# Will this change to a Trainium2 kernel pass its check?

The kernel runs 3 model parts in a row (whispe, codegen350, persimmon) on the 8 cores of one Trainium2 chip. It is written with Tile and Bass and kept as a source tree under src/, which a build step joins into one file. The check builds it, runs it in the instruction-level simulator with the race detector on, and compares the outputs with a reference. The source before the change passes.

## The change

~~~diff
--- a/src/codegen350/tables.py
+++ b/src/codegen350/tables.py
@@ -1,30 +1,28 @@
 from src.common.types import BF
 SEMS = ("tb_tp", "tb_ev", "tb_mm", "tb_out")
 def pe_turn(k):
-    k.pe.wait_ge(k.s["ln_ea"], 1)
-    k.pe.wait_ge(k.s["ln_eb"], 1)
     k.pe.wait_ge(k.s["c_ld2"], 16 * 5)
-    out = k.bank[2][:].bitcast(BF)
+    out = k.bank[6][:].bitcast(BF)
     for i, name in enumerate(("cos", "sin")):
         for m in range(4):
             at = 512 * i + 128 * m
             tp = k.pe.transpose(out[0:16, at:at + 128], k.t[name][:, m], k.t["ident"][:])
     tp.then_inc(k.s["tb_tp"], 1)
-def act_turned(k):
-    k.act.wait_ge(k.s["tb_tp"], 1)
-    k.act.wait_ge(k.s["c_pool"], 12)
-    src = k.bank[2][:].bitcast(BF)
-    for i, name in enumerate(("cosT", "sinT")):
-        out = k.t[name][0:16, :].rearrange("a (p m) -> a m p", m=4)
-        k.act.copy(out, src[0:16, 512 * i:512 * i + 512].rearrange("a (m p) -> a m p", m=4)).then_inc(k.s["tb_ev"], 1)
+def act_turned(k, i):
+    if i == 0:
+        k.act.wait_ge(k.s["tb_tp"], 1)
+        k.act.wait_ge(k.s["c_pool"], 12)
+    src = k.bank[6][0:16, 256 * i:256 * i + 256].bitcast(BF)
+    out = k.t[("cosT", "sinT")[i]][0:16, :].rearrange("a (p m) -> a m p", m=4)
+    k.act.copy(out, src.rearrange("a (m p) -> a m p", m=4)).then_inc(k.s["tb_ev"], 1)
 def pe_spread(k):
     spread = k.t["spread"][:].rearrange("p h x i e -> p (h x i e)")
     k.pe.wait_ge(k.s["c_pool"], 19)
     k.pe.wait_ge(k.s["tb_ev"], 2)
-    k.pe.matmul(k.bank[2][:], spread[0:17], k.t["cosT"][0:17, :], start=True, stop=True).then_inc(k.s["tb_mm"], 1)
-    k.pe.matmul(k.bank[3][:], spread[0:16], k.t["sinT"][0:16, :], start=True, stop=True).then_inc(k.s["tb_mm"], 1)
+    k.pe.matmul(k.bank[6][:], spread[0:17], k.t["cosT"][0:17, :], start=True, stop=True).then_inc(k.s["tb_mm"], 1)
+    k.pe.matmul(k.bank[7][:], spread[0:16], k.t["sinT"][0:16, :], start=True, stop=True).then_inc(k.s["tb_mm"], 1)
 def dve_tables(k):
     for i, name in enumerate(("ctab", "stab")):
         k.dve.wait_ge(k.s["tb_mm"], i + 1)
-        k.dve.tensor_copy(k.t[name][:], k.bank[2 + i][:]).then_inc(k.s["tb_out"], 1)
+        k.dve.tensor_copy(k.t[name][:], k.bank[6 + i][:]).then_inc(k.s["tb_out"], 1)
 
--- a/src/common/consts.py
+++ b/src/common/consts.py
@@ -2,7 +2,7 @@
 from src.common.types import ALU, AX
 NEG = -(2.0 ** 100)
 LOADED = (16 * 5, 16 * 10, 16 * 5)
-BANK = (6, 3, 0)
+BANK = (6, 4, 0)
 SEMS = ("c_pool", "c_ld0", "c_ld1", "c_ld2", "c_cols", "c_vec", "c_sel")
 IDENT, FILLED, SHAPED = 2, 12, 19
 def _row(k, queue, dst, name, sem):
--- a/src/main.py
+++ b/src/main.py
@@ -37,12 +37,12 @@
         with tc.tile_critical(name="first", done=done):
             first.emit(k, loads)
             done |= ends.first(k, places)
-        for g in (0, 1):
-            f1.store(k, g)
+        f1.store(k, 0)
         done = {}
         with tc.tile_critical(name="second", done=done):
             second.emit(k, loads)
             done |= ends.second(k)
+        f1.store(k, 1)
         for j in (0, 1):
             f2.store(k, j)
         done = {}
--- a/src/persimmon/plan.py
+++ b/src/persimmon/plan.py
@@ -3,7 +3,7 @@
 PLACES = {
     "own3": Place(B, (128, 8, 32), BF, "hand3", "mlp3"),
     "nall3": Place(B + KB, (128, 8, 8, 32), BF, "hand3", "mlp3"),
-    "hT3": Place(B + 5 * KB, (128, 16, 256), BF, "mlp3", "mlp3"),
+    "hT3": Place(A + 9 * KB, (128, 16, 256), BF, "hand3", "mlp3"),
     "rl0": Place(B + 13 * KB, (128, 256), F32, "mlp3", "mlp3"),
     "rl1": Place(B + 14 * KB, (128, 256), F32, "mlp3", "mlp3"),
     "hid3": Place(B + 15 * KB, (128, 8, 2, 128), BF, "mlp3", "mlp3"),
--- a/src/persimmon/up.py
+++ b/src/persimmon/up.py
@@ -1,6 +1,7 @@
 from src.common.plan import COL
 from src.common.types import ACT, ALU
 from src.persimmon.config import HIDDEN
+BANKS = (6, 7, 4, 5)
 SEMS = ("u3_gb", "u3_mm", "u3_rl", "u3_sq")
 REMOTE = ("r_e6a", "r_e6b")
 def dve_gain(k):
@@ -13,7 +14,13 @@
             out = k.t["hT3"][:, n].rearrange("p (m r i) -> p m r i", m=2, r=8)
             k.dve.tensor_scalar(out, src, vf[:, g + n:g + n + 1], vf[:, b + n:b + n + 1], ALU.mult, ALU.add).then_inc(k.s["u3_gb"], 1)
 def pe(k, tile):
-    out = k.bank[4 + tile % 4][:, 0:256]
+    out = k.bank[BANKS[tile % 4]][:, 0:256]
+    if tile == 0:
+        k.pe.wait_ge(k.s["y0_a"], 1)
+        k.pe.wait_ge(k.s["y0_b"], 1)
+    if tile == 2:
+        k.pe.wait_ge(k.s["y1_a"], 1)
+        k.pe.wait_ge(k.s["y1_b"], 1)
     if tile >= 4:
         k.pe.wait_ge(k.s["u3_sq"], tile - 3)
     for x in range(16):
@@ -27,10 +34,10 @@
     if tile >= 2:
         k.act.wait_ge(k.s["u3_sq"], tile - 1)
     k.act.wait_ge(k.s["u3_mm"], tile + 1)
-    k.act.activation(k.t[f"rl{tile % 2}"][:], k.bank[4 + tile % 4][:, 0:256], ACT.Relu, bias=k.t["vf"][:, b:b + 1]).then_inc(k.s["u3_rl"], 1)
+    k.act.activation(k.t[f"rl{tile % 2}"][:], k.bank[BANKS[tile % 4]][:, 0:256], ACT.Relu, bias=k.t["vf"][:, b:b + 1]).then_inc(k.s["u3_rl"], 1)
 def dve_square(k, tile):
     b = COL["persimmon_b_up"] + tile
     k.dve.wait_ge(k.s["u3_rl"], tile + 1)
     out = k.t["hid3"][:, tile].rearrange("p m t -> p (m t)")
-    k.dve.scalar_tensor_tensor(out, k.bank[4 + tile % 4][:, 0:256], k.t["vf"][:, b:b + 1], k.t[f"rl{tile % 2}"][:], ALU.add, ALU.mult).then_inc(k.s["u3_sq"], 1)
+    k.dve.scalar_tensor_tensor(out, k.bank[BANKS[tile % 4]][:, 0:256], k.t["vf"][:, b:b + 1], k.t[f"rl{tile % 2}"][:], ALU.add, ALU.mult).then_inc(k.s["u3_sq"], 1)
 
--- a/src/schedule/ends.py
+++ b/src/schedule/ends.py
@@ -1,6 +1,6 @@
 from src.common import arena
 SECOND = (
-    "hid2 wd2 wo2 mixT2 part0 part1 land20 land21 land22 land23 sel ones ident bd2 y0 y10 y11 half vf own3 nall3 hT3 hid3 "
+    "hid2 wd2 wo2 mixT2 part0 part1 land20 land21 land22 land23 sel ones ident bd2 y0 y10 y11 half vf x1h x1l land14 land15 bd1 own3 nall3 hT3 hid3 "
     "lm_st lm_mv lm_ve lm_rs lm_nb lm_n wu30 wu31 wu32 wu33 rl0 rl1 wd33"
 )
 THIRD = "hid3 wd30 wd31 wd32 wd33 part0 part1 part2 part3 land30 land31 land32 land33 ones bd3 ident y11 sel y20 y21 got20 got21"
@@ -13,20 +13,21 @@
     return {(k.s[f"p{i}"], v): [k.t[f"part{i}"][:]] for i, v in values.items()}
 def first(k, places):
     t = k.t
-    done = {(k.s["end1"], 4): _all(k, places, "start", "mlp2", but=("land20", "land21", "wd33")) + [k.d["y00"][:, :], k.d["y01"][:, :]]}
+    done = {(k.s["end1"], 4): _all(k, places, "start", "mlp2", but=("land20", "land21", "wd33", "y10", "y11", "hT3")) + [k.d["y00"][:, :]]}
     done |= {(k.s["w8"], 16): [t["wu30"][:]], (k.s["w9"], 16): [t["wu31"][:]], (k.s["w0"], 64): [t["wu32"][:]], (k.s["w1"], 32): [t["wu33"][:]]}
     done |= {(k.s["w2"], 32): [t["wd30"][:]], (k.s["w3"], 32): [t["wd31"][:]], (k.s["w4"], 32): [t["wd32"][:]], (k.s["w5"], 64): [t["wo2"][:]]}
     done |= _parts(k, {0: 32, 1: 32, 2: 32, 3: 32})
-    done |= {(k.s["sent"], 16 * 10): [t["y0"][:], t["own2"][:]]}
+    done |= {(k.s["sent"], 16 * 9): [t["y0"][:], t["own2"][:]]}
     done |= {(k.s["r_hello"], 16): [t["hello"][:]]}
-    done |= {(k.s["r_y00"], 16): [k.d["y00"][:, :]], (k.s["r_y01"], 16): [k.d["y01"][:, :]]}
+    done |= {(k.s["r_y00"], 16): [k.d["y00"][:, :]]}
     return done
 def second(k):
     t = k.t
-    done = {(k.s["end2"], 4): _listed(k, SECOND, range(8)) + [k.d["y10"][:, :], k.d["y11"][:, :]]}
+    done = {(k.s["end2"], 4): _listed(k, SECOND, range(8)) + [k.d[n][:, :] for n in ("y01", "y10", "y11")]}
     done |= {(k.s["w5"], 16): [t["wd33"][:]]}
     done |= _parts(k, {0: 16, 1: 16})
-    done |= {(k.s["sent"], 16 * 4): [t["y10"][:], t["y11"][:]]}
+    done |= {(k.s["sent"], 16 * 5): [t["y0"][:], t["y10"][:], t["y11"][:]]}
+    done |= {(k.s["r_y01"], 16): [k.d["y01"][:, :]]}
     done |= {(k.s["r_y10"], 16): [k.d["y10"][:, :]], (k.s["r_y11"], 16): [k.d["y11"][:, :]]}
     return done
 def third(k):
--- a/src/schedule/first.py
+++ b/src/schedule/first.py
@@ -50,8 +50,7 @@
     k.pool.wait_ge(k.s["r_e4b"], 16)
     for q in (4, 5):
         mlp.pool_part(k, q, f"e3{q}", f"land1{q}")
-    for g in (0, 1):
-        f1.pool_collect(k, g)
+    f1.pool_collect(k, 0)
     for q in (6, 7):
         mlp.pool_part(k, q, f"e5{m2.PIECES[q][0]}", f"land2{m2.PIECES[q][0]}")
 def dve(k):
@@ -72,8 +71,8 @@
     n1.lift(k, 5)
     consts.dve_sel(k)
     q1.dve_values(k, 1)
+    consts.dve_columns(k, 1)
     a1.dve(k)
-    consts.dve_columns(k, 1)
     u0, u1 = o1.NORM
     own.dve_stats(k, u0)
     own.dve_moments(k, u0)
@@ -86,11 +85,12 @@
     own.dve_lift(k, u1)
     o1.dve_low(k, 1)
     consts.dve_columns(k, 2)
-    tb.dve_tables(k)
     for g in (0, 1):
         mlp.dve_gain(k, m1.FFN[g])
     for q in range(4):
         mlp.dve_part(k, q, m1.BANKS[q][1])
+        if q == 2:
+            tb.dve_tables(k)
     q2.dve_pads(k)
     own.dve_stats(k, HAND2)
     own.dve_moments(k, HAND2)
@@ -102,7 +102,6 @@
     for n in (0, 1):
         q2.dve_products(k, n)
     q2.dve_values(k)
-    f1.dve_rows(k)
     a2.dve(k)
     for q in (6, 7):
         mlp.dve_part(k, q, m2.PIECES[q][1][1])
@@ -126,22 +125,24 @@
     own.act_keep(k, u1)
     own.act_scale(k, u1)
     own.act_lift(k, u1)
-    tb.act_turned(k)
     for tile in range(4):
         mlp.act_gelu(k, m1.FFN[0], tile)
     for q in range(4):
         mlp.act_part(k, q, m1.BANKS[q][0])
-    for tile in range(4):
+        if q < 2:
+            tb.act_turned(k, q)
+    for tile in (0, 1):
         mlp.act_gelu(k, m1.FFN[1], tile)
     own.act_keep(k, HAND2)
     own.act_scale(k, HAND2)
     own.act_lift(k, HAND2)
+    for tile in (2, 3):
+        mlp.act_gelu(k, m1.FFN[1], tile)
     for q in (4, 5):
         mlp.act_part(k, q, m1.BANKS[q][0])
+    q2.act_values(k)
     for n in (0, 1):
         q2.act_turned(k, n)
-    q2.act_values(k)
-    f1.act_rows(k)
     a2.act(k)
     for tile in range(4):
         mlp.act_gelu(k, m2.FFN, tile)
@@ -162,24 +163,25 @@
     n1.pe_turn(k, 5)
     q1.pe(k, 1)
     q1.pe_values(k, 1)
-    warm.pe(k, 6, 0)
+    k.pe.wait_ge(k.s["q1_vv"], 1)
+    consts.pe_columns(k, 1)
     a1.pe(k)
     k.pe.wait_ge(k.s["a1_mx"], 24)
-    consts.pe_columns(k, 1)
-    o1.pe(k, 0)
+    o1.pe_open(k, 0)
+    a1.pe_last(k, 4)
     o1.pe_open(k, 1)
+    a1.pe_last(k, 5)
+    for i in (0, 1):
+        o1.pe_half(k, 0, i)
     o1.pe_half(k, 1, 0)
-    k.pe.wait_ge(k.s["c_vec"], 3)
     own.pe_turn(k, o1.NORM[0])
     o1.pe_half(k, 1, 1)
+    k.pe.wait_ge(k.s["ln_lo"], 2)
+    consts.pe_columns(k, 2)
     k.pe.wait_ge(k.s["a1_mn"], 6)
     k.pe.wait_ge(k.s["a1_lf"], 6)
     own.pe_turn(k, o1.NORM[1])
-    tb.pe_turn(k)
-    k.pe.wait_ge(k.s["ln_lo"], 2)
-    consts.pe_columns(k, 2)
-    warm.pe(k, 4, 3)
-    tb.pe_spread(k)
+    warm.pe(k, 8, 3)
     big, small = m1.FFN
     k.pe.wait_ge(k.s["ln_lo"], 4)
     k.pe.wait_ge(k.s["ln_ea"], 2)
@@ -190,26 +192,33 @@
             mlp.pe_up(k, big, tile, half)
     k.pe.wait_ge(k.s["w4"], 16)
     k.pe.wait_ge(k.s["ge"], 4)
-    k.pe.wait_ge(k.s["tb_out"], 2)
     k.pe.wait_ge(k.s["c_vec"], 4)
     for q in range(4):
         if q >= 2:
             k.pe.wait_ge(k.s["da"], q - 1)
             k.pe.wait_ge(k.s["db"], q - 1)
         mlp.pe_down(k, big, q, m1.BANKS[q])
-    for tile in range(4):
+        if q == 0:
+            tb.pe_turn(k)
+        if q == 2:
+            tb.pe_spread(k)
+    k.pe.wait_ge(k.s["tb_out"], 2)
+    f1.pe_residual(k, 0)
+    for tile in (0, 1):
         mlp.pe_up(k, small, tile)
-    f1.pe_residual(k, 0)
     f1.pe_sum(k, 0)
+    for tile in (2, 3):
+        mlp.pe_up(k, small, tile)
     k.pe.wait_ge(k.s["da"], 4)
     k.pe.wait_ge(k.s["db"], 4)
+    own.pe_turn(k, HAND2)
     k.pe.wait_ge(k.s["ge"], 8)
     mlp.pe_down(k, small, 0, m1.BANKS[4])
-    own.pe_turn(k, HAND2)
+    warm.pe(k, 3, 4)
     k.pe.wait_ge(k.s["da"], 5)
     k.pe.wait_ge(k.s["db"], 5)
     mlp.pe_down(k, small, 1, m1.BANKS[5])
-    warm.pe(k, 10, 4)
+    warm.pe(k, 3, 4)
     k.pe.wait_ge(k.s["da"], 6)
     k.pe.wait_ge(k.s["db"], 6)
     k.pe.wait_ge(k.s["w5"], 64)
@@ -220,14 +229,10 @@
     for n in (0, 1):
         q2.pe_rotate(k, n)
     q2.pe_values(k)
+    mlp.pe_up(k, m2.FFN, 1)
+    a2.pe_first_scores(k)
     k.pe.wait_ge(k.s["ln_na"], 3)
     k.pe.wait_ge(k.s["ln_nc"], 3)
-    f1.pe_residual(k, 1)
-    f1.pe_sum(k, 1)
-    mlp.pe_up(k, m2.FFN, 1)
-    a2.pe_first_scores(k)
-    k.pe.wait_ge(k.s["y0_a"], 1)
-    k.pe.wait_ge(k.s["y0_b"], 1)
     mlp.pe_up(k, m2.FFN, 2)
     a2.pe_block(k, 0)
     mlp.pe_up(k, m2.FFN, 3)
--- a/src/schedule/second.py
+++ b/src/schedule/second.py
@@ -1,15 +1,17 @@
 from src.codegen350 import finish as f2
 from src.codegen350 import mlp as m2
-from src.common import mlp, stream
+from src.common import mlp, stream, warm
 from src.common import ownnorm as own
 from src.persimmon import up as u3
 from src.schedule.common import end
+from src.whispe import finish as f1
 def pool(k):
     for q in (8, 9):
         mlp.pool_part(k, q, f"e5{m2.PIECES[q][0]}", f"land2{m2.PIECES[q][0]}")
     own.pool_rstd(k, f2.HAND3)
     own.pool_gather_halves(k, f2.HAND3, "e6", "nall3")
     k.pool.wait_ge(k.s["r_e6b"], 16)
+    f1.pool_collect(k, 1)
     for j in (1, 0):
         f2.pool_collect(k, j)
 def dve(k):
@@ -19,8 +21,9 @@
     own.dve_moments(k, f2.HAND3)
     own.dve_scale(k, f2.HAND3)
     own.dve_lift(k, f2.HAND3)
+    f1.dve_rows(k)
+    f2.dve_rows(k)
     u3.dve_gain(k)
-    f2.dve_rows(k)
     for tile in range(8):
         u3.dve_square(k, tile)
 def act(k):
@@ -29,6 +32,7 @@
     own.act_keep(k, f2.HAND3)
     own.act_scale(k, f2.HAND3)
     own.act_lift(k, f2.HAND3)
+    f1.act_rows(k)
     f2.act_rows(k)
     for tile in range(8):
         u3.act_relu(k, tile)
@@ -37,13 +41,14 @@
         m2.pe_down(k, q)
     f2.pe_residual(k, 1)
     f2.pe_sum(k, 1)
-    own.pe_turn(k, f2.HAND3)
     k.pe.wait_ge(k.s["da"], 10)
     k.pe.wait_ge(k.s["db"], 10)
+    f1.pe_residual(k, 1)
+    f1.pe_sum(k, 1)
+    own.pe_turn(k, f2.HAND3)
     f2.pe_residual(k, 0)
     f2.pe_sum(k, 0)
-    k.pe.wait_ge(k.s["y1_a"], 1)
-    k.pe.wait_ge(k.s["y1_b"], 1)
+    warm.pe(k, 8, 3)
     for tile in range(8):
         u3.pe(k, tile)
 def emit(k, loads):
--- a/src/whispe/attention.py
+++ b/src/whispe/attention.py
@@ -1,4 +1,5 @@
 from src.common import softmax as sm
+from src.common import warm
 from src.whispe.config import Attn as C
 SEMS = sm.sems(C)
 def pe(k):
@@ -6,7 +7,10 @@
     k.pe.wait_ge(k.s["q1_vv"], 2)
     k.pe.wait_ge(k.s["q1_pad"], 5)
     sm.pe_scores(k, C, 0)
+    warm.pe(k, 8, 5)
     sm.pe_scores(k, C, 1)
+    warm.pe(k, 5, 5)
+    k.pe.wait_ge(k.s["c_vec"], 3)
     for b in (0, 1, 2):
         sm.pe_rows(k, C, b)
         if b < 2:
@@ -22,9 +26,9 @@
                 sm.pe_mix(k, C, 2 * b - 1)
         if b:
             sm.pe_turn(k, C, 2 * b - 1)
-    for n in (4, 5):
-        sm.pe_mix(k, C, n)
-        sm.pe_turn(k, C, n)
+def pe_last(k, n):
+    sm.pe_mix(k, C, n)
+    sm.pe_turn(k, C, n)
 def dve(k):
     for n in (0, 1, 2, 3):
         sm.dve_max(k, C, n)
--- a/src/whispe/plan.py
+++ b/src/whispe/plan.py
@@ -30,8 +30,8 @@
         "mixR10": Place(_b + 1536, (128, 8, 64), BF, "attn1", "out1"),
         "mixR11": Place(_b + 2560, (128, 8, 32), BF, "attn1", "out1"),
         "xo": Place(_b + 3 * KB, (96, 1024), BF, "start", "out1"),
-        "x1h": Place(_b + 5 * KB, (96, 1024), BF, "out1", "hand2"),
-        "x1l": Place(_b + 7 * KB, (96, 1024), BF, "out1", "hand2"),
+        "x1h": Place(_b + 5 * KB, (96, 1024), BF, "out1", "hand3"),
+        "x1l": Place(_b + 7 * KB, (96, 1024), BF, "out1", "hand3"),
         "ln_n": Place(_b + 9 * KB, (96, 1024), BF, "out1", "hand2"),
         "own10": Place(_b + 11 * KB, (128, 8, 64), BF, "out1", "mlp1"),
         "own11": Place(_b + 12 * KB, (128, 8, 32), BF, "out1", "mlp1"),
@@ -45,6 +45,6 @@
         "ln_rs": Place(_b + 31 * KB + 128, (96, 8), F32, "out1", "hand2"),
         "ln_nb": Place(_b + 31 * KB + 160, (96, 8), F32, "out1", "hand2"),
     }
-    | {f"land1{q}": Place(_b + 32 * KB + 2 * KB * q, (128, 1024), BF, "mlp1", "hand2") for q in range(6)}
+    | {f"land1{q}": Place(_b + 32 * KB + 2 * KB * q, (128, 1024), BF, "mlp1", "hand2" if q < 4 else "hand3") for q in range(6)}
 )
 
~~~

## Review

The diff reorders f1, tables, attention and warm steps in src/schedule/first.py and moves PSUM banks in tables.py from 2 and 3 to 6 and 7. This look, taken from the hunk headers of first.py, asks what stands on the PE queue around those hunks, and which waits precede each moved step.

~~~text
$ cat -n src/schedule/first.py | sed -n '146,225p'
146	    for tile in range(4):
147	        mlp.act_gelu(k, m2.FFN, tile)
148	        sm.act_lift(k, a2.C, tile)
149	    for q in (6, 7):
150	        mlp.act_part(k, q, m2.PIECES[q][1][0])
151	def pe(k):
152	    k.pe.wait_ge(k.s["c_pool"], 12)
153	    n1.pe_turn(k, 0)
154	    consts.pe_columns(k, 0)
155	    for m in (1, 2, 3):
156	        n1.pe_turn(k, m)
157	    fold.pe(k)
158	    warm.pe(k, 2, 2)
159	    q1.pe(k, 0)
160	    n1.pe_turn(k, 4)
161	    q1.pe_values(k, 0)
162	    n1.pe_turn(k, 5)
163	    q1.pe(k, 1)
164	    q1.pe_values(k, 1)
165	    warm.pe(k, 6, 0)
166	    a1.pe(k)
167	    k.pe.wait_ge(k.s["a1_mx"], 24)
168	    consts.pe_columns(k, 1)
169	    o1.pe(k, 0)
170	    o1.pe_open(k, 1)
171	    o1.pe_half(k, 1, 0)
172	    k.pe.wait_ge(k.s["c_vec"], 3)
173	    own.pe_turn(k, o1.NORM[0])
174	    o1.pe_half(k, 1, 1)
175	    k.pe.wait_ge(k.s["a1_mn"], 6)
176	    k.pe.wait_ge(k.s["a1_lf"], 6)
177	    own.pe_turn(k, o1.NORM[1])
178	    tb.pe_turn(k)
179	    k.pe.wait_ge(k.s["ln_lo"], 2)
180	    consts.pe_columns(k, 2)
181	    warm.pe(k, 4, 3)
182	    tb.pe_spread(k)
183	    big, small = m1.FFN
184	    k.pe.wait_ge(k.s["ln_lo"], 4)
185	    k.pe.wait_ge(k.s["ln_ea"], 2)
186	    k.pe.wait_ge(k.s["ln_eb"], 2)
187	    k.pe.wait_ge(k.s["w3"], 16)
188	    for half in (0, 1):
189	        for tile in range(4):
190	            mlp.pe_up(k, big, tile, half)
191	    k.pe.wait_ge(k.s["w4"], 16)
192	    k.pe.wait_ge(k.s["ge"], 4)
193	    k.pe.wait_ge(k.s["tb_out"], 2)
194	    k.pe.wait_ge(k.s["c_vec"], 4)
195	    for q in range(4):
196	        if q >= 2:
197	            k.pe.wait_ge(k.s["da"], q - 1)
198	            k.pe.wait_ge(k.s["db"], q - 1)
199	        mlp.pe_down(k, big, q, m1.BANKS[q])
200	    for tile in range(4):
201	        mlp.pe_up(k, small, tile)
202	    f1.pe_residual(k, 0)
203	    f1.pe_sum(k, 0)
204	    k.pe.wait_ge(k.s["da"], 4)
205	    k.pe.wait_ge(k.s["db"], 4)
206	    k.pe.wait_ge(k.s["ge"], 8)
207	    mlp.pe_down(k, small, 0, m1.BANKS[4])
208	    own.pe_turn(k, HAND2)
209	    k.pe.wait_ge(k.s["da"], 5)
210	    k.pe.wait_ge(k.s["db"], 5)
211	    mlp.pe_down(k, small, 1, m1.BANKS[5])
212	    warm.pe(k, 10, 4)
213	    k.pe.wait_ge(k.s["da"], 6)
214	    k.pe.wait_ge(k.s["db"], 6)
215	    k.pe.wait_ge(k.s["w5"], 64)
216	    for half in (0, 1):
217	        q2.pe(k, half)
218	    k.pe.wait_ge(k.s["w6"], 16)
219	    mlp.pe_up(k, m2.FFN, 0)
220	    for n in (0, 1):
221	        q2.pe_rotate(k, n)
222	    q2.pe_values(k)
223	    k.pe.wait_ge(k.s["ln_na"], 3)
224	    k.pe.wait_ge(k.s["ln_nc"], 3)
225	    f1.pe_residual(k, 1)
~~~

Lines 151 to 225 show the old PE order and its waits: tables after own.pe_turn, mlp.pe_down q from 2 on guarded by da and db, f1.pe_residual 1 after ln_na and ln_nc. Since the diff moves tables, columns, u3 and warm to other banks, this look over src asks which banks each step uses and where the BANK lists are set.

~~~text
$ grep -rnE 'bank\[|BANK|PIECES =|FFN =' src
src/common/warm.py:4:        k.pe.matmul(k.bank[bank][:].rearrange("p (a b) -> p a b", a=4), k.t["ident"][:], rhs, start=True, stop=True)
src/common/mlp.py:28:    out = k.bank[bank][:, col:col + 8 * f.tokens].rearrange("p (r t) -> p r t", r=8)
src/common/mlp.py:41:    src = k.bank[bank][:, col:col + 8 * f.tokens].rearrange("p (r m i) -> p r m i", r=8, m=n)
src/common/mlp.py:47:        cols, out = slice(512 * half, 512 * half + 512), k.bank[banks[half]][:]
src/common/mlp.py:57:    k.act.copy(k.t[f"part{q % 4}"][:, 0:512], k.bank[bank][:]).then_inc(k.s["da"], 1)
src/common/mlp.py:62:    k.dve.tensor_copy(k.t[f"part{q % 4}"][:, 512:1024], k.bank[bank][:]).then_inc(k.s["db"], 1)
src/common/consts.py:5:BANK = (6, 3, 0)
src/common/consts.py:31:            mm = k.pe.matmul(k.bank[BANK[step]][:, at + x:at + x + 1], row[:, j::cols], k.t["ones"][0:1, 0:1], start=True, stop=True)
src/common/consts.py:34:    bank = k.bank[BANK[step]]
src/common/consts.py:36:    k.dve.tensor_copy(k.t["vf"][:, STEP[step]:STEP[step + 1]], bank[:, 0:STEP[step + 1] - STEP[step]]).then_inc(k.s["c_vec"], 1)
src/common/consts.py:38:        k.dve.tensor_copy(k.t["vb"][:], bank[:, 8:16]).then_inc(k.s["c_vec"], 1)
src/common/softmax.py:14:        rows, bank = slice(64 * h, 64 * h + 64), k.bank[c.sbanks[i % len(c.sbanks)]]
src/common/softmax.py:16:        mm = k.pe.matmul(bank[:, 0:k1 - k0], q[rows, 128 * m:128 * m + 128], keys[rows, k0:k1], start=True, stop=not c.causal)
src/common/softmax.py:18:            mm = k.pe.matmul(bank[:, k1 - k0 - 128:k1 - k0], k.t["ident"][:], k.t["mask"][:], start=False, stop=True)
src/common/softmax.py:25:        src = k.bank[c.sbanks[i % len(c.sbanks)]][:, 0:k1 - k0]
src/common/softmax.py:36:    bank, nm = k.bank[c.lbanks[r0 % 2]], k.t[c.p + "_nm"]
src/common/softmax.py:46:            mm = k.pe.matmul(bank[pad:pad + 1, 128 * u:128 * u + 128], nm[:, 2 * b + u, h:h + 1], k.t["ident"][:], start=True, stop=True)
src/common/softmax.py:49:    bank, j = k.bank[c.lbanks[first_run(c, b) % 2]], c.blocks[b]
src/common/softmax.py:53:        k.act.copy(k.t[f"q{c.layer}{h}"][pad, 256 * j:256 * j + 256], bank[pad, 0:256]).then_inc(k.s[c.p + "_re"], 1)
src/common/softmax.py:57:    bank, q, keys = k.bank[c.lbanks[r % 2]], k.t[f"q{c.layer}{h}"], k.t[f"k{c.layer}{h}"]
src/common/softmax.py:65:        mm = k.pe.matmul(bank[:, at:at + w], keys[:, 128 * kt:128 * kt + 128], q[:, q1:q1 + w], start=True, stop=not masked)
src/common/softmax.py:67:            mm = k.pe.matmul(bank[:, at:at + 128], k.t["ident"][:], k.t["maskT"][:], start=False, stop=True)
src/common/softmax.py:77:    k.act.activation(k.t[f"pT{c.layer}{b % 2}"][:, h, col:col + width], k.bank[c.lbanks[r % 2]][:, 0:width], ACT.Exp, scale=SCALE).then_inc(k.s[c.p + "_ex"], 1)
src/common/softmax.py:80:    pT, v, bank = k.t[f"pT{c.layer}{b % 2}"], k.t[f"v{c.layer}"], k.bank[c.mbank]
src/common/softmax.py:87:            mm = k.pe.matmul(bank[:, 128 * h:128 * h + 65], pT[:, h, p:p + 128], v[:, kt, h, 0:65], start=kt == 0, stop=kt == c.keys[n][-1])
src/common/softmax.py:90:    bank, rc = k.bank[c.mbank][:, 0:256].rearrange("p (h e) -> p h e", h=2), k.t[c.p + "_rc"]
src/common/softmax.py:92:    k.dve.reciprocal(rc[:, n], bank[:, :, 64]).then_inc(k.s[c.p + "_rc"], 1)
src/common/softmax.py:97:    k.dve.tensor_tensor(out, bank[:, :, 0:64], rc[:, n].unsqueeze(2).broadcast_to([128, 2, 64]), ALU.mult).then_inc(k.s[c.p + "_mn"], 1)
src/common/softmax.py:102:    k.pe.transpose(k.bank[c.tbank][:].bitcast(BF)[:, 0:128], k.t[f"mix{c.layer}"][:, n % 2], k.t["ident"][:]).then_inc(k.s[c.p + "_tr"], 1)
src/common/softmax.py:106:    k.act.copy(out, k.bank[c.tbank][:].bitcast(BF)[:, 0:128].rearrange(pattern, **sizes)).then_inc(k.s[c.p + "_lf"], 1)
src/common/ownnorm.py:19:    k.dve.bn_stats(st[o.r, 0:6], k.bank[o.x[0]][o.r, :])
src/common/ownnorm.py:21:    k.dve.bn_stats(st[o.r, 6:12], k.bank[o.x[1]][o.r, :]).then_inc(k.s["ln_st"], 1)
src/common/ownnorm.py:35:        k.act.copy(k.t[o.keep][o.r, 512 * i:512 * i + 512], k.bank[o.x[i]][o.r, :]).then_inc(k.s["ln_hi"], 1)
src/common/ownnorm.py:41:    k.dve.tensor_scalar(k.t[o.scratch + "_n"][o.r, 0:512], k.bank[o.x[0]][o.r, :], mv[o.r, 0:1], rs[o.r, 0:1], ALU.subtract, ALU.mult).then_inc(k.s["ln_na"], 1)
src/common/ownnorm.py:47:    k.act.activation(k.t[o.scratch + "_n"][o.r, 512:1024], k.bank[o.x[1]][o.r, :], ACT.Identity, bias=nb[o.r, 0:1], scale=rs[o.r, 0:1]).then_inc(k.s["ln_nc"], 1)
src/common/ownnorm.py:53:        out = k.bank[o.turned[c // 4]][:].bitcast(BF)[:, ng * (c % 4):ng * (c % 4) + ng]
src/common/ownnorm.py:60:    src = k.bank[o.turned[0]][:].bitcast(BF)[:, 0:4 * ng].rearrange("p (c t) -> p c t", c=4)
src/common/ownnorm.py:65:    src = k.bank[o.turned[1]][:].bitcast(BF)[:, 0:4 * ng].rearrange("p (c t) -> p c t", c=4)
src/whispe/norm_in.py:51:    out, n = k.bank[m % 2][:].bitcast(BF), k.t[f"n{m % 3}"]
src/whispe/norm_in.py:56:    src = k.bank[m % 2][:].bitcast(BF).rearrange("p (c t) -> p c t", c=8)
(101 lines in all)
~~~

That list of 101 lines was cut off inside src/whispe/norm_in.py: BANK is (6, 3, 0), pe_columns writes k.bank[BANK[step]], and softmax and ownnorm take banks from configuration objects. For the rest, this look over src asks which numbers the configurations and direct uses give, so that banks 4, 6 and 7 can be traced.

~~~text
$ grep -rnE 'k\.bank\[[0-9A-Zg-mit+ ]+[^a-z.]|BANKS ?=|PIECES ?=|Attn\(|Own\(|sbanks|FFN ?=|(HAND[0-9]|NORM) ?=|def pe_open|def pe_half' src
src/common/consts.py:31:            mm = k.pe.matmul(k.bank[BANK[step]][:, at + x:at + x + 1], row[:, j::cols], k.t["ones"][0:1, 0:1], start=True, stop=True)
src/common/consts.py:34:    bank = k.bank[BANK[step]]
src/common/softmax.py:12:        if i >= len(c.sbanks):
src/common/softmax.py:13:            k.pe.wait_ge(k.s[c.p + "_mx"], i - len(c.sbanks) + 1)
src/common/softmax.py:14:        rows, bank = slice(64 * h, 64 * h + 64), k.bank[c.sbanks[i % len(c.sbanks)]]
src/common/softmax.py:25:        src = k.bank[c.sbanks[i % len(c.sbanks)]][:, 0:k1 - k0]
src/common/ownnorm.py:5:class Own(NamedTuple):
src/whispe/config.py:23:    sbanks, lbanks, mbank, tbank = (0, 1, 2, 3), (4, 5), 6, 7
src/whispe/norm_in.py:51:    out, n = k.bank[m % 2][:].bitcast(BF), k.t[f"n{m % 3}"]
src/whispe/norm_in.py:56:    src = k.bank[m % 2][:].bitcast(BF).rearrange("p (c t) -> p c t", c=8)
src/whispe/mlp.py:5:FFN = (
src/whispe/mlp.py:9:BANKS = ((0, 1), (2, 3), (0, 1), (2, 3), (0, 1), (0, 1))
src/whispe/fold.py:11:    w, bank = k.t["wqkv1"], k.bank[7]
src/whispe/fold.py:22:    vf, bank = k.t["vf"], k.bank[7]
src/whispe/outproj.py:8:NORM = tuple(Own(g, ROWS[g], (4 * g, 4 * g + 1), (4 * g + 2, 4 * g + 3), "x1h", f"own1{g}", "ln") for g in (0, 1))
src/whispe/outproj.py:16:def pe_open(k, g):
src/whispe/outproj.py:23:        out, cols = k.bank[4 * g + i][r, :], slice(512 * i, 512 * i + 512)
src/whispe/outproj.py:26:def pe_half(k, g, i):
src/whispe/outproj.py:34:        mm = k.pe.matmul(k.bank[4 * g + i][r, :], k.t[f"mixR1{g}"][:, c], k.t[f"wo1{c // 4}"][:, c % 4, cols], start=False, stop=c == 7)
src/whispe/outproj.py:45:        k.dve.tensor_tensor(k.t["x1l"][r, cols], k.bank[4 * g + i][r, :], k.t["x1h"][r, cols], ALU.subtract).then_inc(k.s["ln_lo"], 1)
src/whispe/finish.py:8:        out, cols = k.bank[6 + i][r, :], slice(512 * i, 512 * i + 512)
src/whispe/finish.py:18:            mm = k.pe.matmul(k.bank[6 + i][r, :], sel, k.t[f"land1{first + m}"][:, 512 * i:512 * i + 512], start=False, stop=m == n - 1)
src/whispe/finish.py:24:    k.act.copy(k.t["y0"][r, 0:512], k.bank[6][r, :]).then_inc(k.s["y0_a"], 1)
src/whispe/finish.py:28:    k.dve.tensor_copy(k.t["y0"][r, 512:1024], k.bank[7][r, :]).then_inc(k.s["y0_b"], 1)
src/whispe/qkv.py:18:            out = k.bank[2 + 3 * g + i][:, 0:128 * (b - a)]
src/whispe/qkv.py:26:        out = k.bank[4 + 3 * g][:, 128 * (m - a):128 * (m - a) + 128]
src/whispe/qkv.py:37:        bank = k.bank[2 + 3 * g + i]
src/whispe/qkv.py:44:    src = k.bank[4 + 3 * g][:, 0:128 * (b - a)].rearrange("p (t h e) -> p t h e", t=b - a, h=2)
src/persimmon/down.py:4:PIECES = {10: (0, 0, (0, 1)), 11: (1, 0, (2, 3)), 12: (0, 1, (0, 1)), 13: (1, 1, (2, 3))}
src/persimmon/up.py:16:    out = k.bank[4 + tile % 4][:, 0:256]
src/persimmon/up.py:30:    k.act.activation(k.t[f"rl{tile % 2}"][:], k.bank[4 + tile % 4][:, 0:256], ACT.Relu, bias=k.t["vf"][:, b:b + 1]).then_inc(k.s["u3_rl"], 1)
src/persimmon/up.py:35:    k.dve.scalar_tensor_tensor(out, k.bank[4 + tile % 4][:, 0:256], k.t["vf"][:, b:b + 1], k.t[f"rl{tile % 2}"][:], ALU.add, ALU.mult).then_inc(k.s["u3_sq"], 1)
src/persimmon/finish.py:8:        out, cols, half = k.bank[BANK][32 * n:32 * n + 32, :], slice(512 * n, 512 * n + 512), n % 2
src/persimmon/finish.py:18:            mm = k.pe.matmul(k.bank[BANK][32 * n:32 * n + 32, :], sel, k.t[f"land3{x}"][:, 512 * half:512 * half + 512], start=False, stop=m == 1)
src/persimmon/finish.py:23:    k.act.copy(k.t[f"y2{block}"][:], k.bank[BANK][r, :]).then_inc(k.s["y2_a"], 1)
src/schedule/common.py:21:HAND2 = ownnorm.Own(2, (0, 64), (6, 7), (2, 3), "y0", "own2", "ln")
src/schedule/ends.py:11:    return [k.t[n][:] for n in names.split()] + [k.bank[i][:] for i in banks]
src/codegen350/config.py:13:    sbanks, lbanks, mbank, tbank = (0, 1), (2, 3), 0, 1
src/codegen350/tables.py:7:    out = k.bank[2][:].bitcast(BF)
src/codegen350/tables.py:16:    src = k.bank[2][:].bitcast(BF)
(56 lines in all)
~~~

Results give HAND2 = x (6, 7), turned (2, 3), attention sbanks (0, 1, 2, 3), lbanks (4, 5), mbank 6, tbank 7, and finish banks 6 and 7, but the codegen350 finish part was cut off. Hazard candidates: warm overwriting lifted bank 3, tables against banks 6 and 7, u3 against y0, columns in bank 4. This look, from the f2 import, asks what f2 uses.

~~~text
$ grep -rnE . src/codegen350/finish.py
1:from src.common.exchange import collect
2:from src.common.ownnorm import Own
3:SEMS = ("y1_x", "y1_a", "y1_b")
4:REMOTE = ("r_y10", "r_y11")
5:HAND3 = Own(3, (0, 32), (0, 1), (2, 3), "y11", "own3", "lm")
6:BANKS = ((4, 5), (0, 1))
7:def pe_residual(k, j):
8:    for i in (0, 1):
9:        out, cols = k.bank[BANKS[j][i]][0:32, :], slice(512 * i, 512 * i + 512)
10:        k.pe.matmul(out, k.t["ones"][0:1, 0:32], k.t["bd2"][:, cols], start=True, stop=False)
11:        k.pe.matmul(out, k.t["ident"][0:64, 32 * j:32 * j + 32], k.t["y0"][0:64, cols], start=False, stop=False)
12:def pe_sum(k, j):
13:    for u in (0, 1):
14:        k.pe.wait_ge(k.s[f"r_e5{2 * j + u}"], 16)
15:        for i in (0, 1):
16:            sel = k.t["sel"][:, 80 - 16 * u:112 - 16 * u]
17:            mm = k.pe.matmul(k.bank[BANKS[j][i]][0:32, :], sel, k.t[f"land2{2 * j + u}"][:, 512 * i:512 * i + 512], start=False, stop=u == 1)
18:            if u:
19:                mm.then_inc(k.s["ln_x" if j else "y1_x"], 1)
20:def act_rows(k):
21:    k.act.wait_ge(k.s["y1_x"], 1)
22:    k.act.copy(k.t["y10"][:, 0:512], k.bank[BANKS[0][0]][0:32, :]).then_inc(k.s["y1_a"], 1)
23:def dve_rows(k):
24:    k.dve.wait_ge(k.s["y1_x"], 2)
25:    k.dve.tensor_copy(k.t["y10"][:, 512:1024], k.bank[BANKS[0][1]][0:32, :]).then_inc(k.s["y1_b"], 1)
26:def pool_collect(k, j):
27:    if j:
28:        k.pool.wait_ge(k.s["ln_hi"], 8)
29:    else:
30:        k.pool.wait_ge(k.s["y1_a"], 1)
31:        k.pool.wait_ge(k.s["y1_b"], 1)
32:    collect(k, f"y1{j}", k.d[f"y1{j}"][:, :], k.t[f"y1{j}"][:])
33:def store(k, j):
34:    k.sp.dma_start(k.outs[1][256 * j:256 * j + 256, :], k.d[f"y1{j}"][:, :])
~~~

The configuration lines show that Own is defined in src/common/ownnorm.py and carries x and turned banks. This look, from own.pe_turn in the diff, asks which semaphores pe_turn waits for, and what the lift that reads the turned banks signals.

~~~text
$ cat -n src/common/ownnorm.py | sed -n '5,84p'
5	class Own(NamedTuple):
6	    u: int
7	    rows: tuple
8	    x: tuple
9	    turned: tuple
10	    keep: str
11	    own: str
12	    scratch: str
13	    @property
14	    def r(self):
15	        return slice(*self.rows)
16	def dve_stats(k, o):
17	    st = k.t[o.scratch + "_st"]
18	    k.dve.wait_ge(k.s["ln_x"], 2 * o.u + 1)
19	    k.dve.bn_stats(st[o.r, 0:6], k.bank[o.x[0]][o.r, :])
20	    k.dve.wait_ge(k.s["ln_x"], 2 * o.u + 2)
21	    k.dve.bn_stats(st[o.r, 6:12], k.bank[o.x[1]][o.r, :]).then_inc(k.s["ln_st"], 1)
22	def dve_moments(k, o):
23	    mv, ve = k.t[o.scratch + "_mv"], k.t[o.scratch + "_ve"]
24	    k.dve.wait_ge(k.s["ln_st"], o.u + 1)
25	    k.dve.bn_aggr(mv[o.r], k.t[o.scratch + "_st"][o.r]).then_inc(k.s["ln_ag"], 1)
26	    k.dve.wait_ge(k.s["ln_ag"], o.u + 1)
27	    k.dve.tensor_scalar_add(ve[o.r, 0:1], mv[o.r, 1:2], EPS).then_inc(k.s["ln_ve"], 1)
28	def pool_rstd(k, o):
29	    k.pool.wait_ge(k.s["ln_ve"], o.u + 1)
30	    rs, ve = k.t[o.scratch + "_rs"], k.t[o.scratch + "_ve"]
31	    k.pool.tensor_tensor(rs[o.r, 0:1], ve[o.r, 0:1], k.t["half"][o.r, 0:1], ALU.pow).then_inc(k.s["ln_pw"], 1)
32	def act_keep(k, o):
33	    k.act.wait_ge(k.s["ln_st"], o.u + 1)
34	    for i in (0, 1):
35	        k.act.copy(k.t[o.keep][o.r, 512 * i:512 * i + 512], k.bank[o.x[i]][o.r, :]).then_inc(k.s["ln_hi"], 1)
36	def dve_scale(k, o):
37	    mv, rs, nb = (k.t[o.scratch + x] for x in ("_mv", "_rs", "_nb"))
38	    k.dve.wait_ge(k.s["ln_pw"], o.u + 1)
39	    k.dve.tensor_scalar(nb[o.r, 0:1], mv[o.r, 0:1], rs[o.r, 0:1], -1.0, ALU.mult, ALU.mult).then_inc(k.s["ln_nb"], 1)
40	    k.dve.wait_ge(k.s["ln_hi"], 2 * o.u + 1)
41	    k.dve.tensor_scalar(k.t[o.scratch + "_n"][o.r, 0:512], k.bank[o.x[0]][o.r, :], mv[o.r, 0:1], rs[o.r, 0:1], ALU.subtract, ALU.mult).then_inc(k.s["ln_na"], 1)
42	def act_scale(k, o):
43	    if o.u:
44	        k.act.wait_ge(k.s["ln_tp"], 2 * o.u)
45	    k.act.wait_ge(k.s["ln_nb"], o.u + 1)
46	    rs, nb = k.t[o.scratch + "_rs"], k.t[o.scratch + "_nb"]
47	    k.act.activation(k.t[o.scratch + "_n"][o.r, 512:1024], k.bank[o.x[1]][o.r, :], ACT.Identity, bias=nb[o.r, 0:1], scale=rs[o.r, 0:1]).then_inc(k.s["ln_nc"], 1)
48	def pe_turn(k, o):
49	    k.pe.wait_ge(k.s["ln_na"], o.u + 1)
50	    k.pe.wait_ge(k.s["ln_nc"], o.u + 1)
51	    n, ng = k.t[o.scratch + "_n"], o.rows[1] - o.rows[0]
52	    for c in range(8):
53	        out = k.bank[o.turned[c // 4]][:].bitcast(BF)[:, ng * (c % 4):ng * (c % 4) + ng]
54	        tp = k.pe.transpose(out, n[o.r, c::8], k.t["ident"][o.r, o.r])
55	        if c % 4 == 3:
56	            tp.then_inc(k.s["ln_tp"], 1)
57	def act_lift(k, o):
58	    ng = o.rows[1] - o.rows[0]
59	    k.act.wait_ge(k.s["ln_tp"], 2 * o.u + 1)
60	    src = k.bank[o.turned[0]][:].bitcast(BF)[:, 0:4 * ng].rearrange("p (c t) -> p c t", c=4)
61	    k.act.copy(k.t[o.own][:, 0:4], src).then_inc(k.s["ln_ea"], 1)
62	def dve_lift(k, o):
63	    ng = o.rows[1] - o.rows[0]
64	    k.dve.wait_ge(k.s["ln_tp"], 2 * o.u + 2)
65	    src = k.bank[o.turned[1]][:].bitcast(BF)[:, 0:4 * ng].rearrange("p (c t) -> p c t", c=4)
66	    k.dve.tensor_copy(k.t[o.own][:, 4:8], src).then_inc(k.s["ln_eb"], 1)
67	def pool_gather(k, o, name, hall):
68	    k.pool.wait_ge(k.s["ln_ea"], o.u + 1)
69	    k.pool.wait_ge(k.s["ln_eb"], o.u + 1)
70	    gather(k, name, k.t[hall][:].rearrange("p r c t -> p r (c t)"), k.t[o.own][:].rearrange("p c t -> p (c t)"))
71	def pool_gather_halves(k, o, name, hall):
72	    n = 4 * (o.rows[1] - o.rows[0])
73	    dst, src = k.t[hall][:].rearrange("p r c t -> p r (c t)"), k.t[o.own][:].rearrange("p c t -> p (c t)")
74	    for half, lifted in enumerate(("ln_ea", "ln_eb")):
75	        k.pool.wait_ge(k.s[lifted], o.u + 1)
76	        gather(k, name + "ab"[half], dst[:, :, n * half:n * half + n], src[:, n * half:n * half + n])
~~~

The f2 file gives HAND3 = x (0, 1), turned (2, 3) and sums in banks (4, 5) and (0, 1); own.pe_turn waits for ln_na and ln_nc, while act_lift and dve_lift read banks 2 and 3 and raise ln_ea and ln_eb. The new second.py puts warm.pe(k, 8, 3) after that turn. This look asks whether warm waits and how much of the bank it writes.

~~~text
$ cat -n src/common/warm.py | sed -n '1,10p'
1	def pe(k, count, bank):
2	    rhs = k.t["ones"][:].unsqueeze(1).broadcast_to([128, 4, 128])
3	    for _ in range(count):
4	        k.pe.matmul(k.bank[bank][:].rearrange("p (a b) -> p a b", a=4), k.t["ident"][:], rhs, start=True, stop=True)
~~~

Lines 1 to 4 of warm.py hold no wait and write the whole bank with bare matmuls. This look, from the second.py hunks, asks what stands on the DVE, ACT, Pool and PE queues of the second section, and whether any step between own.pe_turn for HAND3 and the added warm could come after the DVE lift of bank 3.

~~~text
$ cat -n src/schedule/second.py | sed -n '1,70p'
1	from src.codegen350 import finish as f2
2	from src.codegen350 import mlp as m2
3	from src.common import mlp, stream
4	from src.common import ownnorm as own
5	from src.persimmon import up as u3
6	from src.schedule.common import end
7	def pool(k):
8	    for q in (8, 9):
9	        mlp.pool_part(k, q, f"e5{m2.PIECES[q][0]}", f"land2{m2.PIECES[q][0]}")
10	    own.pool_rstd(k, f2.HAND3)
11	    own.pool_gather_halves(k, f2.HAND3, "e6", "nall3")
12	    k.pool.wait_ge(k.s["r_e6b"], 16)
13	    for j in (1, 0):
14	        f2.pool_collect(k, j)
15	def dve(k):
16	    for q in (8, 9):
17	        mlp.dve_part(k, q, m2.PIECES[q][1][1])
18	    own.dve_stats(k, f2.HAND3)
19	    own.dve_moments(k, f2.HAND3)
20	    own.dve_scale(k, f2.HAND3)
21	    own.dve_lift(k, f2.HAND3)
22	    u3.dve_gain(k)
23	    f2.dve_rows(k)
24	    for tile in range(8):
25	        u3.dve_square(k, tile)
26	def act(k):
27	    for q in (8, 9):
28	        mlp.act_part(k, q, m2.PIECES[q][1][0])
29	    own.act_keep(k, f2.HAND3)
30	    own.act_scale(k, f2.HAND3)
31	    own.act_lift(k, f2.HAND3)
32	    f2.act_rows(k)
33	    for tile in range(8):
34	        u3.act_relu(k, tile)
35	def pe(k):
36	    for q in (8, 9):
37	        m2.pe_down(k, q)
38	    f2.pe_residual(k, 1)
39	    f2.pe_sum(k, 1)
40	    own.pe_turn(k, f2.HAND3)
41	    k.pe.wait_ge(k.s["da"], 10)
42	    k.pe.wait_ge(k.s["db"], 10)
43	    f2.pe_residual(k, 0)
44	    f2.pe_sum(k, 0)
45	    k.pe.wait_ge(k.s["y1_a"], 1)
46	    k.pe.wait_ge(k.s["y1_b"], 1)
47	    for tile in range(8):
48	        u3.pe(k, tile)
49	def emit(k, loads):
50	    stream.issue(k, loads, 15)
51	    pool(k)
52	    act(k)
53	    dve(k)
54	    pe(k)
55	    end(k, "end2")
~~~

In second.py the DVE lift stands after parts 8 and 9, stats, moments and scale; on PE, in the change, f2.pe_residual and f2.pe_sum stand between own.pe_turn for HAND3 and warm. f2.pe_sum waits for r_e50 and r_e51, so their raiser decides. This look over src asks who sends pieces 0 and 1, and which lines place or list hT3 and land14.

~~~text
$ grep -rnE 'e5\{|PIECES\[|^PIECES|hT3|\bA =|\bB =|A \+ |land1|def (pool_part|exchange|send|scatter|collect|gather)|r_e5|REMOTE|\bda\b.*wait|s\["da"\]|ln_e[ab]' src
src/main.py:33:        sems.take(k, names.LOCAL, names.REMOTE)
src/bringup/base.py:62:def gather(k, mine, every, pattern, **kw):
src/bringup/l2.py:112:    land1 = k.big.tile([64, 8, 1024], BF, name="land1")
src/bringup/l2.py:113:    gather(k, y1[:], land1[:], dict(repeat="R p f -> S p R f"))
src/bringup/l2.py:114:    store_tokens(k, land1, k.outs[1], 2)
src/common/mlp.py:57:    k.act.copy(k.t[f"part{q % 4}"][:, 0:512], k.bank[bank][:]).then_inc(k.s["da"], 1)
src/common/mlp.py:63:def pool_part(k, q, name, land):
src/common/mlp.py:64:    k.pool.wait_ge(k.s["da"], q + 1)
src/common/exchange.py:5:def gather(k, name, dst, src, local="sent"):
src/common/exchange.py:11:def collect(k, name, dst, src):
src/common/ownnorm.py:4:SEMS = ("ln_x", "ln_st", "ln_ag", "ln_ve", "ln_pw", "ln_hi", "ln_nb", "ln_na", "ln_nc", "ln_tp", "ln_ea", "ln_eb", "ln_lo")
src/common/ownnorm.py:61:    k.act.copy(k.t[o.own][:, 0:4], src).then_inc(k.s["ln_ea"], 1)
src/common/ownnorm.py:66:    k.dve.tensor_copy(k.t[o.own][:, 4:8], src).then_inc(k.s["ln_eb"], 1)
src/common/ownnorm.py:68:    k.pool.wait_ge(k.s["ln_ea"], o.u + 1)
src/common/ownnorm.py:69:    k.pool.wait_ge(k.s["ln_eb"], o.u + 1)
src/common/ownnorm.py:74:    for half, lifted in enumerate(("ln_ea", "ln_eb")):
src/whispe/mlp.py:3:REMOTE = ("r_e20a", "r_e20b", "r_e21") + tuple(f"r_e3{q}" for q in range(6))
src/whispe/plan.py:48:    | {f"land1{q}": Place(_b + 32 * KB + 2 * KB * q, (128, 1024), BF, "mlp1", "hand2") for q in range(6)}
src/whispe/outproj.py:7:REMOTE = ("r_e10", "r_e11")
src/whispe/finish.py:4:REMOTE = ("r_y00", "r_y01")
src/whispe/finish.py:18:            mm = k.pe.matmul(k.bank[6 + i][r, :], sel, k.t[f"land1{first + m}"][:, 512 * i:512 * i + 512], start=False, stop=m == n - 1)
src/persimmon/down.py:3:REMOTE = tuple(f"r_e7{x}" for x in range(4))
src/persimmon/down.py:4:PIECES = {10: (0, 0, (0, 1)), 11: (1, 0, (2, 3)), 12: (0, 1, (0, 1)), 13: (1, 1, (2, 3))}
src/persimmon/down.py:6:    m, block, banks = PIECES[q]
src/persimmon/down.py:10:        k.pe.wait_ge(k.s["da"], q - 1)
src/persimmon/down.py:18:    mlp.act_part(k, q, PIECES[q][2][0])
src/persimmon/down.py:20:    mlp.dve_part(k, q, PIECES[q][2][1])
src/persimmon/plan.py:6:    "hT3": Place(B + 5 * KB, (128, 16, 256), BF, "mlp3", "mlp3"),
src/persimmon/plan.py:13:    "got21": Place(A + KB, (64, 8, 512), BF, "hand3", "end"),
src/persimmon/up.py:5:REMOTE = ("r_e6a", "r_e6b")
src/persimmon/up.py:13:            out = k.t["hT3"][:, n].rearrange("p (m r i) -> p m r i", m=2, r=8)
src/persimmon/up.py:23:        mm = k.pe.matmul(out, k.t[f"wu3{n // 4}"][:, n % 4, tile::HIDDEN], k.t["hT3"][:, n], start=x == 0, stop=x == 15)
src/persimmon/finish.py:3:REMOTE = ("r_y20", "r_y21")
src/schedule/common.py:20:REMOTE = ("r_hello",) + o1.REMOTE + m1.REMOTE + f1.REMOTE + q2.REMOTE + m2.REMOTE + f2.REMOTE + u3.REMOTE + d3.REMOTE + f3.REMOTE
src/schedule/ends.py:3:    "hid2 wd2 wo2 mixT2 part0 part1 land20 land21 land22 land23 sel ones ident bd2 y0 y10 y11 half vf own3 nall3 hT3 hid3 "
src/schedule/first.py:47:        mlp.pool_part(k, q, f"e3{q}", f"land1{q}")
src/schedule/first.py:52:        mlp.pool_part(k, q, f"e3{q}", f"land1{q}")
src/schedule/first.py:56:        mlp.pool_part(k, q, f"e5{m2.PIECES[q][0]}", f"land2{m2.PIECES[q][0]}")
src/schedule/first.py:108:        mlp.dve_part(k, q, m2.PIECES[q][1][1])
src/schedule/first.py:150:        mlp.act_part(k, q, m2.PIECES[q][1][0])
(79 lines in all)
~~~

Pool_part for parts 6 and 7 (first.py line 56) and 8 and 9 (second.py line 9) send e5 and precede pool_rstd for HAND3, so r_e50 and r_e51 cannot carry the later DVE lift. Another hazard is memory: hT3 moves to A + 9 KB. This look, from plan.py lines, asks which places end at mlp2 or later.

~~~text
$ grep -rnE 'Place\(.*"(mlp2|hand3|mlp3|end)"\)|land1\{q\}.*Place|^_?[ABab] ?=|^_?[ABab], |STEPS|PHASES|def _all|def _listed' src
src/common/plan.py:31:    "y0": Place(RING + 8 * KB, (96, 1024), BF, "hand2", "end"),
src/common/plan.py:32:} | {f"part{i}": Place(RING + 2 * KB * i, (128, 1024), BF, "mlp1", "end") for i in range(4)}
src/whispe/plan.py:3:_a, _b = A, B
src/whispe/plan.py:48:    | {f"land1{q}": Place(_b + 32 * KB + 2 * KB * q, (128, 1024), BF, "mlp1", "hand2") for q in range(6)}
src/persimmon/plan.py:4:    "own3": Place(B, (128, 8, 32), BF, "hand3", "mlp3"),
src/persimmon/plan.py:5:    "nall3": Place(B + KB, (128, 8, 8, 32), BF, "hand3", "mlp3"),
src/persimmon/plan.py:6:    "hT3": Place(B + 5 * KB, (128, 16, 256), BF, "mlp3", "mlp3"),
src/persimmon/plan.py:7:    "rl0": Place(B + 13 * KB, (128, 256), F32, "mlp3", "mlp3"),
src/persimmon/plan.py:8:    "rl1": Place(B + 14 * KB, (128, 256), F32, "mlp3", "mlp3"),
src/persimmon/plan.py:9:    "hid3": Place(B + 15 * KB, (128, 8, 2, 128), BF, "mlp3", "mlp3"),
src/persimmon/plan.py:10:    "y20": Place(B + 27 * KB, (64, 512), BF, "mlp3", "end"),
src/persimmon/plan.py:11:    "y21": Place(B + 36 * KB, (64, 512), BF, "mlp3", "end"),
src/persimmon/plan.py:12:    "got20": Place(B + 28 * KB, (64, 8, 512), BF, "mlp3", "end"),
src/persimmon/plan.py:13:    "got21": Place(A + KB, (64, 8, 512), BF, "hand3", "end"),
src/persimmon/plan.py:14:} | {f"land3{q}": Place(B + 19 * KB + 2 * KB * q, (128, 1024), BF, "mlp3", "mlp3") for q in range(4)}
src/schedule/ends.py:7:def _all(k, places, first, last, but=()):
src/schedule/ends.py:10:def _listed(k, names, banks):
src/codegen350/plan.py:6:    | {f"land2{m}": Place(A + 32 * KB + 2 * KB * m, (128, 1024), BF, "mlp2", "hand3") for m in range(4)}
src/codegen350/plan.py:7:    | {f"y1{j}": Place(A + 40 * KB + 2 * KB * j, (32, 1024), BF, "hand3", "end") for j in (0, 1)}
src/codegen350/plan.py:12:    "lm_st": Place(A + 44 * KB + 128, (32, 12), F32, "hand3", "hand3"),
src/codegen350/plan.py:13:    "lm_mv": Place(A + 44 * KB + 192, (32, 2), F32, "hand3", "hand3"),
src/codegen350/plan.py:14:    "lm_ve": Place(A + 44 * KB + 224, (32, 8), F32, "hand3", "hand3"),
src/codegen350/plan.py:15:    "lm_rs": Place(A + 44 * KB + 256, (32, 8), F32, "hand3", "hand3"),
src/codegen350/plan.py:16:    "lm_nb": Place(A + 44 * KB + 288, (32, 8), F32, "hand3", "hand3"),
src/codegen350/plan.py:17:    "lm_n": Place(A + 46 * KB, (32, 1024), BF, "hand3", "hand3"),
src/codegen350/plan.py:21:    "hall2": Place(A + KB, (128, 8, 8, 64), BF, "hand2", "mlp2"),
src/codegen350/plan.py:27:    "mixT2": Place(A + 27 * KB, (128, 4, 128), BF, "attn2", "mlp2"),
src/codegen350/plan.py:28:    "hid2": Place(A + 28 * KB, (128, 4, 4, 128), BF, "mlp2", "mlp2"),
~~~

The diff has hT3 at A + 9 KB, straight after got21 (A + KB, 8 × 512 × 2 bytes = 8 KB), and x1h at B + 5 KB after nall3 (B + KB, 8 × 8 × 32 × 2 bytes = 4 KB). This look, from the first.py hunks, asks which order DVE and ACT keep, for the first warm on bank 3 and possible wait cycles.

~~~text
$ cat -n src/schedule/first.py | sed -n '56,135p'
56	        mlp.pool_part(k, q, f"e5{m2.PIECES[q][0]}", f"land2{m2.PIECES[q][0]}")
57	def dve(k):
58	    q1.dve_pads(k)
59	    n1.dve_moments(k, 0)
60	    n1.dve_moments(k, 1)
61	    n1.dve_scale(k, 0)
62	    n1.dve_moments(k, 2)
63	    consts.dve_columns(k, 0)
64	    n1.dve_moments(k, 3)
65	    n1.lift(k, 1)
66	    fold.dve(k)
67	    n1.lift(k, 3)
68	    n1.dve_moments(k, 4)
69	    n1.dve_moments(k, 5)
70	    n1.dve_scale(k, 5)
71	    q1.dve_values(k, 0)
72	    n1.lift(k, 5)
73	    consts.dve_sel(k)
74	    q1.dve_values(k, 1)
75	    a1.dve(k)
76	    consts.dve_columns(k, 1)
77	    u0, u1 = o1.NORM
78	    own.dve_stats(k, u0)
79	    own.dve_moments(k, u0)
80	    own.dve_scale(k, u0)
81	    own.dve_lift(k, u0)
82	    o1.dve_low(k, 0)
83	    own.dve_stats(k, u1)
84	    own.dve_moments(k, u1)
85	    own.dve_scale(k, u1)
86	    own.dve_lift(k, u1)
87	    o1.dve_low(k, 1)
88	    consts.dve_columns(k, 2)
89	    tb.dve_tables(k)
90	    for g in (0, 1):
91	        mlp.dve_gain(k, m1.FFN[g])
92	    for q in range(4):
93	        mlp.dve_part(k, q, m1.BANKS[q][1])
94	    q2.dve_pads(k)
95	    own.dve_stats(k, HAND2)
96	    own.dve_moments(k, HAND2)
97	    own.dve_scale(k, HAND2)
98	    own.dve_lift(k, HAND2)
99	    for q in (4, 5):
100	        mlp.dve_part(k, q, m1.BANKS[q][1])
101	    mlp.dve_gain(k, m2.FFN)
102	    for n in (0, 1):
103	        q2.dve_products(k, n)
104	    q2.dve_values(k)
105	    f1.dve_rows(k)
106	    a2.dve(k)
107	    for q in (6, 7):
108	        mlp.dve_part(k, q, m2.PIECES[q][1][1])
109	def act(k):
110	    consts.act_early(k)
111	    n1.act_scale(k, 1)
112	    n1.lift(k, 0)
113	    n1.act_scale(k, 2)
114	    n1.act_scale(k, 3)
115	    n1.lift(k, 2)
116	    fold.act(k)
117	    n1.act_scale(k, 4)
118	    q1.act_evacuate(k, 0)
119	    n1.lift(k, 4)
120	    q1.act_evacuate(k, 1)
121	    a1.act(k)
122	    u0, u1 = o1.NORM
123	    own.act_keep(k, u0)
124	    own.act_scale(k, u0)
125	    own.act_lift(k, u0)
126	    own.act_keep(k, u1)
127	    own.act_scale(k, u1)
128	    own.act_lift(k, u1)
129	    tb.act_turned(k)
130	    for tile in range(4):
131	        mlp.act_gelu(k, m1.FFN[0], tile)
132	    for q in range(4):
133	        mlp.act_part(k, q, m1.BANKS[q][0])
134	    for tile in range(4):
135	        mlp.act_gelu(k, m1.FFN[1], tile)
~~~

DVE runs dve_lift for NORM[0] before dve_scale for NORM[1], so ln_na at 2, awaited by own.pe_turn, orders the first warm on bank 3. A cycle is open: the diff puts q2.act_values before q2.act_turned on ACT, while PE runs q2.pe_rotate before q2.pe_values. This look asks which q2 semaphores each of these waits for and raises.

~~~text
$ grep -rnE 's\["q2_|k\.s\[C\.p|def (act_turned|act_values|pe_rotate|pe_values|dve_products|dve_values|dve_pads|pe)\(' src/codegen350
src/codegen350/tables.py:13:def act_turned(k):
src/codegen350/attention.py:5:    k.pe.wait_ge(k.s["q2_pad"], 5)
src/codegen350/attention.py:6:    k.pe.wait_ge(k.s["q2_ev"], 4)
src/codegen350/attention.py:7:    k.pe.wait_ge(k.s["q2_vv"], 1)
src/codegen350/qkv.py:4:def dve_pads(k):
src/codegen350/qkv.py:7:        k.dve.memset(k.t[f"q2{h}"][pad], 0.0).then_inc(k.s["q2_pad"], 1)
src/codegen350/qkv.py:8:        k.dve.memset(k.t[f"k2{h}"][pad], 1.0).then_inc(k.s["q2_pad"], 1)
src/codegen350/qkv.py:9:    k.dve.memset(k.t["v2"][:, :, :, 64:65], 1.0).then_inc(k.s["q2_pad"], 1)
src/codegen350/qkv.py:10:def pe(k, half):
src/codegen350/qkv.py:18:            mm.then_inc(k.s["q2_mm"], 1)
src/codegen350/qkv.py:21:def dve_products(k, n):
src/codegen350/qkv.py:22:    k.dve.wait_ge(k.s["q2_mm"], n + 1)
src/codegen350/qkv.py:26:        k.dve.tensor_tensor(out, _token_order(k.bank[n]), tab, ALU.mult).then_inc(k.s["q2_cs"], 1)
src/codegen350/qkv.py:27:def pe_rotate(k, n):
src/codegen350/qkv.py:29:    k.pe.wait_ge(k.s["q2_cs"], 2 * n + 2)
src/codegen350/qkv.py:32:    k.pe.matmul(bank[:], swap, k.t["qk"[n] + "S"][:], start=False, stop=True).then_inc(k.s["q2_rt"], 1)
src/codegen350/qkv.py:33:def act_turned(k, n):
src/codegen350/qkv.py:35:    k.act.wait_ge(k.s["q2_rt"], n + 1)
src/codegen350/qkv.py:38:        k.act.copy(k.t["qk"[n] + f"2{h}"][r, :], bank[r, :]).then_inc(k.s["q2_ev"], 1)
src/codegen350/qkv.py:39:def act_values(k):
src/codegen350/qkv.py:40:    k.act.wait_ge(k.s["q2_mm"], 3)
src/codegen350/qkv.py:42:    k.act.copy(out, _token_order(k.bank[2])).then_inc(k.s["q2_vt"], 1)
src/codegen350/qkv.py:43:def pe_values(k):
src/codegen350/qkv.py:44:    k.pe.wait_ge(k.s["q2_cs"], 4)
src/codegen350/qkv.py:45:    k.pe.wait_ge(k.s["q2_vt"], 1)
src/codegen350/qkv.py:49:    tp.then_inc(k.s["q2_vp"], 1)
src/codegen350/qkv.py:50:def dve_values(k):
src/codegen350/qkv.py:51:    k.dve.wait_ge(k.s["q2_vp"], 1)
src/codegen350/qkv.py:53:    k.dve.tensor_copy(k.t["v2"][:, :, :, 0:64], src).then_inc(k.s["q2_vv"], 1)
~~~

Lines 39 to 45 of qkv.py show act_values waiting for q2_mm at 3, which does not need act_turned, so no cycle arises there. From the diff's BANK (6, 4, 0) and its c_vec wait ahead of pe_rows, this look asks which waits pe_columns and dve_columns hold, and how c_vec reaches 3 and 4.

~~~text
$ cat -n src/common/consts.py | sed -n '1,48p'
1	from src.common.plan import STEP, VECTORS
2	from src.common.types import ALU, AX
3	NEG = -(2.0 ** 100)
4	LOADED = (16 * 5, 16 * 10, 16 * 5)
5	BANK = (6, 3, 0)
6	SEMS = ("c_pool", "c_ld0", "c_ld1", "c_ld2", "c_cols", "c_vec", "c_sel")
7	IDENT, FILLED, SHAPED = 2, 12, 19
8	def _row(k, queue, dst, name, sem):
9	    queue.dma_start(dst, k.ins[name].rearrange("(o n) -> o n", o=1)).then_inc(k.s[sem], 16)
10	def _vectors(k, queue, step):
11	    for name, parts, cols, first in VECTORS[step]:
12	        at = first - STEP[step]
13	        _row(k, queue, k.t[f"vrow{step}"][:, 128 * at:128 * (at + parts * cols)], name, f"c_ld{step}")
14	def act_early(k):
15	    _vectors(k, k.act, 0)
16	    _row(k, k.act, k.t["bv"][:], "whispe_b_v", "c_ld0")
17	def sp_late(k):
18	    _vectors(k, k.sp, 1)
19	    for dst, name in (("bo", "whispe_b_o"), ("bd1", "whispe_b_down"), ("bd2", "codegen350_b_down"), ("bd3", "persimmon_b_down")):
20	        _row(k, k.sp, k.t[dst][:], name, "c_ld1")
21	    _vectors(k, k.sp, 2)
22	def sp_angles(k):
23	    for name in ("cos", "sin"):
24	        k.sp.dma_start(k.t[name][:], k.ins["codegen350_" + name].rearrange("(p m) d -> p m d", p=128)).then_inc(k.s["c_ld2"], 16)
25	def pe_columns(k, step):
26	    k.pe.wait_ge(k.s[f"c_ld{step}"], LOADED[step])
27	    for name, parts, cols, first in VECTORS[step]:
28	        for x in range(parts * cols):
29	            h, j, at = x // cols, x % cols, first - STEP[step]
30	            row = k.t[f"vrow{step}"][:, 128 * (at + h * cols):128 * (at + h * cols + cols)]
31	            mm = k.pe.matmul(k.bank[BANK[step]][:, at + x:at + x + 1], row[:, j::cols], k.t["ones"][0:1, 0:1], start=True, stop=True)
32	    mm.then_inc(k.s["c_cols"], 1)
33	def dve_columns(k, step):
34	    bank = k.bank[BANK[step]]
35	    k.dve.wait_ge(k.s["c_cols"], step + 1)
36	    k.dve.tensor_copy(k.t["vf"][:, STEP[step]:STEP[step + 1]], bank[:, 0:STEP[step + 1] - STEP[step]]).then_inc(k.s["c_vec"], 1)
37	    if step == 0:
38	        k.dve.tensor_copy(k.t["vb"][:], bank[:, 8:16]).then_inc(k.s["c_vec"], 1)
39	def pool_ident(k):
40	    s = k.s["c_pool"]
41	    k.pool.memset(k.t["ident"][:], 1.0).then_inc(s, 1)
42	    k.pool.wait_ge(s, 1)
43	    k.pool.affine_select(k.t["ident"][:], k.t["ident"][:], [[-1, 128]], ALU.is_equal, 0.0, base=0, channel_multiplier=1).then_inc(s, 1)
44	def pool_fill(k):
45	    t, s = k.t, k.s["c_pool"]
46	    for name, value in (("half", -0.5), ("ones", 1.0), ("sel", 0.0), ("seltmp", 1.0), ("mask", 0.0), ("maskT", 0.0), ("spread", 1.0)):
47	        k.pool.memset(t[name][:], value).then_inc(s, 1)
48	    k.pool.memset(t["swap"][:, :, 0], -1.0).then_inc(s, 1)
~~~

consts.py lines 25 to 38 show c_vec at 2 after step 0 and at 3 after step 1, so the c_vec wait at 3 does follow the bank 4 copy. What remains is whether the second-section warm on bank 3 fails as a race against own.dve_lift for HAND3, for which the lines read show no ordering.

## Verdict

1. The change adds warm.pe(k, 8, 3) in second.py after f2.pe_sum(k, 0) and removes the y1_a and y1_b waits there; up.py now waits for them at tile 2.
2. HAND3 turns into banks (2, 3) (codegen350/finish.py line 5). own.dve_lift reads bank 3 on DVE after ln_tp reaches 8 (ownnorm.py lines 62 to 66) and raises ln_eb. In the old second.py no PE step printed after the turn wrote bank 3.
3. Each warm matmul writes the whole bank without a wait (warm.py lines 1 to 4). Between turn and warm, PE waits for r_e50 and r_e51 (finish.py line 14). Pool sends those pieces before pool_rstd (second.py lines 8 to 10), so they precede the lift. The da and db waits at 10 come before the turn. Nothing orders warm after the lift: this should fire.
4. The first section's warm on bank 3 is safe: dve_lift of NORM[0] precedes dve_scale of NORM[1] (first.py lines 81 to 85), whose ln_na PE awaits.
5. The q2 reorder makes no cycle: act_values waits for q2_mm at 3 (qkv.py line 40). Columns in bank 4 end before c_vec reaches 3 (consts.py lines 36 to 38). hT3 at A + 9 KB follows got21's 8 KB.
6. Still open: pe_open(1) in banks 4 and 5 before the last mix, the other places at A + 9 KB, and the release lists; each weighs less.

Forecast: data race.

## The check

~~~text
tile_stack_whispe_codegen350_persimmon.py: 39 modules, 1662 lines
E   concourse.bass_interp.WorkerRaceCondition: Worker process crashed during simulation: 2 (exit code 1), 3 (exit code 1), 4 (exit code 1), 5 (exit code 1), 7 (exit code 1), 8 (exit code 1)
E   Worker 2 raised bass_rust.PsumBankConflict: PSUM bank conflict (core 1): PE WRITE(bank3) and the earlier DVE READ(bank3) both use PSUM bank 3, partitions 0-31, and nothing orders them: the earlier instruction is DVE instruction #179 and engine PE is only synchronized with DVE instructions through #178. Two engines may not access one 2048-byte PSUM bank within the same 32-partition quadrant at the same time, reads included and whether or not their bytes overlap (here partitions 0-127 on DVE and 0-127 on PE): the bank is one single-ported RAM per partition and the hardware does not arbitrate. On trn2 the NEFF runs to completion and NRT reports TRAINIUM_NC_ERROR_TYPE_PSUM_COLLISION (NRT_EXEC_COMPLETED_WITH_ERR, code 1004), a colliding read can return corrupted data and a colliding Activation or DVE write is mostly dropped; measured for every pairing of a PE write, an Activation read or write and a DVE read or write in one block, clean across quadrants and across banks. Order the two with a semaphore wait, or put them on different banks. (neuron-cc's scheduler fences such pairs, in a
E   Prior Instruction I-2040 : DVE TensorCopy wait:S[ln_tp]>=8 out=[dt.bfloat16@timed_kernel/own3_229_set+128:[[256, 128], [1, 128]]] in=[dt.bfloat16@bank3_set:[[1024, 128], [1, 128]]]  update:S[ln_eb]++1 layer=timed_kernel
E   Current Instruction I-2147 :  PE Matmult out=[dt.float32@bank3_set:[[512, 128], [1, 512]]] in=[dt.bfloat16@timed_kernel/ones_95_set:[[128, 128], [0, 4], [1, 128]], dt.bfloat16@timed_kernel/ident_94_set:[[128, 128], [1, 128]]] start_tensor_calc=True stop_tensor_calc=True tile_size=(128, 128) tile_position=(0, 0)  layer=timed_kernel
E   Prior READ AP: PhysicalAccessPattern(ap=[[1024, 128], [1, 128]], offset=0, dtype=dt.bfloat16, dynamic_ap_info=None, memref='bank3', memsetref='bank3_set', shape_register=None, bass_ap=None)
E   Current WRITE AP: PhysicalAccessPattern(ap=[[512, 128], [1, 512]], offset=0, dtype=dt.float32, dynamic_ap_info=None, memref='bank3', memsetref='bank3_set', shape_register=None, bass_ap=None)
E   Prior Instruction Traceback:
E     File "test_sim_stack_whispe_codegen350_persimmon.py", line 1161, in test_tile_stack_whispe_codegen350_persimmon
E       _rtest()
E     File "test_sim_stack_whispe_codegen350_persimmon.py", line 867, in test_tile_stack_whispe_codegen350_persimmon
E       _ret = tile_stack_whispe_codegen350_persimmon_kernel(tc, ins, outs)
E     File "src/main.py:43, in tile_stack_whispe_codegen350_persimmon_kernel
E       schedule_second__emit(k, loads)
E     File "src/schedule/second.py:58, in schedule_second__emit
E       schedule_second__dve(k)
E     File "src/schedule/second.py:23, in schedule_second__dve
E       common_ownnorm__dve_lift(k, codegen350_finish__HAND3)
E     File "src/common/ownnorm.py:66, in common_ownnorm__dve_lift
E       k.dve.tensor_copy(k.t[o.own][:, 4:8], src).then_inc(k.s["ln_eb"], 1)
E   Current Instruction Traceback:
E     File "test_sim_stack_whispe_codegen350_persimmon.py", line 1161, in test_tile_stack_whispe_codegen350_persimmon
E       _rtest()
E     File "test_sim_stack_whispe_codegen350_persimmon.py", line 867, in test_tile_stack_whispe_codegen350_persimmon
E       _ret = tile_stack_whispe_codegen350_persimmon_kernel(tc, ins, outs)
E     File "src/main.py:43, in tile_stack_whispe_codegen350_persimmon_kernel
E       schedule_second__emit(k, loads)
E     File "src/schedule/second.py:59, in schedule_second__emit
E       schedule_second__pe(k)
E     File "src/schedule/second.py:51, in schedule_second__pe
E       common_warm__pe(k, 8, 3)
E     File "src/common/warm.py:4, in common_warm__pe
E       k.pe.matmul(k.bank[bank][:].rearrange("p (a b) -> p a b", a=4), k.t["ident"][:], rhs, start=True, stop=True)
E   (The other workers' errors are in this exception's `raised`, and on stderr.)
1 failed
~~~

## Finding the cause

The run named PE write and DVE read of bank 3, the lift for HAND3 at DVE instruction 179 and the warm at second.py line 51, with PE synchronised with DVE only through 178. This look at the changed second.py, from that traceback, asks what waits stand ahead of line 51 and whether bank 0 has other users there.

~~~text
$ cat -n src/schedule/second.py | sed -n '17,62p'
17	def dve(k):
18	    for q in (8, 9):
19	        mlp.dve_part(k, q, m2.PIECES[q][1][1])
20	    own.dve_stats(k, f2.HAND3)
21	    own.dve_moments(k, f2.HAND3)
22	    own.dve_scale(k, f2.HAND3)
23	    own.dve_lift(k, f2.HAND3)
24	    f1.dve_rows(k)
25	    f2.dve_rows(k)
26	    u3.dve_gain(k)
27	    for tile in range(8):
28	        u3.dve_square(k, tile)
29	def act(k):
30	    for q in (8, 9):
31	        mlp.act_part(k, q, m2.PIECES[q][1][0])
32	    own.act_keep(k, f2.HAND3)
33	    own.act_scale(k, f2.HAND3)
34	    own.act_lift(k, f2.HAND3)
35	    f1.act_rows(k)
36	    f2.act_rows(k)
37	    for tile in range(8):
38	        u3.act_relu(k, tile)
39	def pe(k):
40	    for q in (8, 9):
41	        m2.pe_down(k, q)
42	    f2.pe_residual(k, 1)
43	    f2.pe_sum(k, 1)
44	    k.pe.wait_ge(k.s["da"], 10)
45	    k.pe.wait_ge(k.s["db"], 10)
46	    f1.pe_residual(k, 1)
47	    f1.pe_sum(k, 1)
48	    own.pe_turn(k, f2.HAND3)
49	    f2.pe_residual(k, 0)
50	    f2.pe_sum(k, 0)
51	    warm.pe(k, 8, 3)
52	    for tile in range(8):
53	        u3.pe(k, tile)
54	def emit(k, loads):
55	    stream.issue(k, loads, 15)
56	    pool(k)
57	    act(k)
58	    dve(k)
59	    pe(k)
60	    end(k, "end2")
~~~

No wait stands between own.pe_turn at line 48 and warm at line 51 beyond those inside f2.pe_sum. Bank 0 holds x of HAND3; ACT keep reads it before act_scale and DVE reads it up to dve_scale, and own.pe_turn waits for ln_nc and ln_na.

The message names a PE write of bank 3 by warm.pe(k, 8, 3) at second.py line 51 against the DVE read of bank 3 by own.dve_lift at line 23 (ownnorm.py line 66). HAND3 turns into banks (2, 3). PE transposes into bank 3 and raises ln_tp to 8, then runs f2.pe_residual(0) and f2.pe_sum(0), whose waits on r_e50 and r_e51 belong to pieces sent before the lift, and starts warm, which has no wait. The lift raises ln_eb to 4, which PE never awaits there. The added warm line set it off. Bank 0, an x bank of HAND3, is finished with by then: own.pe_turn waits for ln_na and ln_nc at 4, which follow the DVE and ACT reads of it in queue order.

~~~diff
--- a/src/schedule/second.py
+++ b/src/schedule/second.py
@@ -48,7 +48,7 @@
     own.pe_turn(k, f2.HAND3)
     f2.pe_residual(k, 0)
     f2.pe_sum(k, 0)
-    warm.pe(k, 8, 3)
+    warm.pe(k, 8, 0)
     for tile in range(8):
         u3.pe(k, tile)
 def emit(k, loads):
~~~

The bank 3 conflict should be gone, and the kernel will likely pass, since the warm matmuls then write a bank whose readers precede the counts that own.pe_turn awaits. The release lists and the early pe_open(1) in banks 4 and 5 remain unread risks.

~~~text
tile_stack_whispe_codegen350_persimmon.py: 39 modules, 1662 lines
Relative error of output 0 in the simulator: 3.503e-03
Relative error of output 1 in the simulator: 4.930e-03
Relative error of output 2 in the simulator: 5.715e-03
1 passed
~~~

## Why

In second.py the change puts warm.pe(k, 8, 3) after own.pe_turn for HAND3, which transposes into banks 2 and 3. own.dve_lift reads bank 3 once ln_tp reaches 8 and then raises ln_eb, but PE awaits no ln_eb there: f2.pe_sum(k, 0) waits for r_e50 and r_e51, and warm.py holds no wait. Worker 2 (core 1) reported this PE write against DVE instruction 179, with PE synchronized only through 178. Changing only the warm's bank to 0 passed; HAND3's reads of bank 0 precede, in DVE and ACT order, the ln_na and ln_nc counts that own.pe_turn awaits.

In these runs, the warm on bank 3, still to be lifted, failed where PE awaited nothing following that read, and the warm on bank 0 held where an awaited count followed the bank's earlier reads.

Read before the verdict: src/schedule/first.py:146-225, src/common/ownnorm.py:5-84, src/common/warm.py:1-10, src/schedule/second.py:1-70, src/schedule/first.py:56-135, src/common/consts.py:1-48.
